# Will this change to a Trainium2 kernel pass its check?

The kernel runs 3 model parts in a row (gpt2xl, stablelm, starcoder3) on the 8 cores of one Trainium2 chip. It is written with Tile and Bass and kept as a source tree under src/, which a build step joins into one file. The check builds it, runs it in the instruction-level simulator with the race detector on, and compares the outputs with a reference. The source before the change passes.

## The change

~~~diff
--- a/src/schedule.py
+++ b/src/schedule.py
@@ -149,25 +149,26 @@
         yield Until("down1")
         yield Lock(True)
         finish = self.last_finish
-        for piece in range(2):
-            share.exchange.add(finish.store(piece))
+        share.exchange.add(finish.store(0))
         share.exchange.open()
         yield from steps
         share.exchange.push(1)
-        for piece in range(2):
-            yield from s("sum1", finish.add(piece))
-            share.exchange.push(1)
+        yield from s("sum1", finish.add(0))
+        share.exchange.push(1)
         share.exchange.close()
-        yield Lock(False)
-        yield Lock(True)
+        moves = len(store.exchange.groups[0])
+        store.exchange.add(finish.store(1))
         store.exchange.open()
         with k.nc.named_scope("out3"):
             out3.project(k, share.every, self.w3, small.rows3, self.residual3.x, store.y)
-        store.exchange.send()
-        yield Lock(False)
-        for piece in range(2):
-            finish.write(k.nc.sync, piece)
+        store.exchange.push(moves)
+        yield from s("sum1", finish.add(1))
+        store.exchange.push(1)
+        store.exchange.close()
+        yield Lock(False)
+        finish.write(k.nc.sync, 0)
         store.write(k.nc.scalar)
+        finish.write(k.nc.sync, 1)
     def second(self):
         k, s, small, heads, att = self.k, self.scoped, self.small, self.heads, self.att
         hT, vec = self.norm1.hT, self.small.first
--- a/src/starcoder3/out.py
+++ b/src/starcoder3/out.py
@@ -26,7 +26,7 @@
         for c in range(4):
             cols = slice(c * OUT_COL, (c + 1) * OUT_COL)
             moves.append(gather(self.out[:, :, cols], self.y[c * SLOT : c * SLOT + B], "R p c -> S p R c"))
-        self.exchange = Exchange(k, moves)
+        self.exchange = Exchange(k, moves, side=True)
     def write(self, queue):
         queue.dma_start(self.k.outs[2][:, :].rearrange("s (r c) -> s r c", r=CORES), self.out[:])
 def project(k, every, w, small, x, y):
~~~

## Review

The diff moves piece 1 of finish from share.exchange into store.exchange and gives store.exchange side=True. This call lists where Exchange and its side argument are defined and used: which files hold them?

~~~text
$ grep -rnE 'Exchange\(|side|class .*Exchange|\.exchange\b' src
src/starcoder3/norm.py:1:from src.common.exchange import EXCHANGE, Exchange, gather
src/starcoder3/norm.py:19:        share = self.exchange(behind)
src/starcoder3/norm.py:45:        return Exchange(self.k, [gather(self.every[:].rearrange("p r k n -> p r (k n)"), self.own[:].rearrange("p k n -> p (k n)"), "R p f -> S p R f")], behind=behind)
src/starcoder3/load.py:46:        side = k.arena.tile("turn_s", [PARTS, PARTS], BF16)
src/starcoder3/load.py:49:        v.tensor_scalar_mul(side[:, 0:half], ident[:, half:HD], cs[:, 1:2])
src/starcoder3/load.py:50:        v.tensor_scalar_mul(side[:, half:HD], ident[:, 0:half], cs[:, 1:2])
src/starcoder3/load.py:51:        v.tensor_add(self.turn[:], self.turn[:], side[:])
src/starcoder3/qkv.py:1:from src.common.exchange import Exchange, scatter
src/starcoder3/qkv.py:33:        self.exchange = Exchange(k, moves)
src/starcoder3/out.py:1:from src.common.exchange import Exchange, gather
src/starcoder3/out.py:20:        self.exchange = Exchange(k, [gather(self.every[:].rearrange("p r h b -> p r (h b)"), own[:].rearrange("p h b -> p (h b)"), "R p f -> S p R f")])
src/starcoder3/out.py:29:        self.exchange = Exchange(k, moves)
src/schedule.py:1:from src.common.exchange import EXCHANGE, SUM
src/schedule.py:83:        swap = self.swap[0].exchange(side=False, more=self.shared.moves())
src/schedule.py:98:        yield from urgent(s("ln2_0", self.norm2[0].run(self.own[0].x1, small.groups, side=False)))
src/schedule.py:135:        new.exchange.open()
src/schedule.py:137:        new.exchange.send()
src/schedule.py:153:            share.exchange.add(finish.store(piece))
src/schedule.py:154:        share.exchange.open()
src/schedule.py:156:        share.exchange.push(1)
src/schedule.py:159:            share.exchange.push(1)
src/schedule.py:160:        share.exchange.close()
src/schedule.py:163:        store.exchange.open()
src/schedule.py:166:        store.exchange.send()
src/schedule.py:187:        wait = self.swap[1].exchange(side=True).open().send()
src/schedule.py:196:        yield from urgent(s("ln2_1", self.norm2[1].run(self.own[1].x1, small.groups, side=True)))
src/schedule.py:206:    def beside(self):
src/schedule.py:222:    interleave(p.chain(), p.second(), p.beside())
src/common/sums.py:1:from src.common.exchange import Exchange, scatter
src/common/sums.py:5:    def __init__(self, k, name, groups, turns, width, side=False):
src/common/sums.py:6:        self.k, self.groups, self.turns, self.width, self.side = k, groups, turns, width, side
src/common/sums.py:8:        self.exchange = None
src/common/sums.py:12:            self.exchange = Exchange(self.k, self._moves(part), self.side).open()
src/common/sums.py:13:            self.exchange.push(t + 1)
src/common/sums.py:15:            self.exchange.push(1)
src/common/sums.py:16:            self.exchange.close()
src/common/exchange.py:17:class Exchange:
src/common/exchange.py:18:    def __init__(self, k, moves, side=False, behind=()):
src/common/exchange.py:19:        self.k, self.side, self.groups = k, side, [list(g) for g in (moves, behind) if g]
src/common/exchange.py:24:        self.block = self.k.tc.collective(replica_groups=GROUPS, shared_outs=outs, sems=len(self.groups), stream="side" if self.side else None)
(64 lines in all)
~~~

Exchange is defined at src/common/exchange.py line 17, and line 24 turns side into the stream argument of tc.collective with one semaphore per group. This call asks what add, open, push, send and close each do with moves, semaphores and groups.

~~~text
$ cat -n src/common/exchange.py | sed -n '1,75p'
1	from src.common.types import CORES
2	GROUPS = [list(range(CORES))]
3	EXCHANGE = 10000
4	SUM = 9000
5	class Move:
6	    def __init__(self, form, out, src, pattern, **sizes):
7	        self.form, self.out, self.src, self.pattern = form, out, src, pattern
8	        self.sizes = dict(sizes)
9	        if form != "repeat":
10	            self.sizes["S"] = CORES
11	    def issue(self, cc, sem):
12	        return cc.remote_dma_broadcast_einops(self.out, self.src, remote_sem=sem, sizes=self.sizes or None, **{self.form: self.pattern})
13	def gather(out, src, pattern, **sizes):
14	    return Move("repeat", out, src, pattern, **sizes)
15	def scatter(out, src, pattern, **sizes):
16	    return Move("rearrange", out, src, pattern, **sizes)
17	class Exchange:
18	    def __init__(self, k, moves, side=False, behind=()):
19	        self.k, self.side, self.groups = k, side, [list(g) for g in (moves, behind) if g]
20	    def add(self, behind):
21	        self.groups.append(list(behind))
22	    def open(self):
23	        outs = [m.out for g in self.groups for m in g]
24	        self.block = self.k.tc.collective(replica_groups=GROUPS, shared_outs=outs, sems=len(self.groups), stream="side" if self.side else None)
25	        self.cc = self.block.__enter__()
26	        self.totals, self.left = [0] * len(self.groups), [(i, m) for i, g in enumerate(self.groups) for m in g]
27	        return self
28	    def push(self, count):
29	        for _ in range(count):
30	            i, move = self.left.pop(0)
31	            self.totals[i] += move.issue(self.cc, self.cc.sems[i])
32	    def close(self):
33	        assert not self.left
34	        waits = [
35	            self.cc.wait_inc(sem, total, acquire=[m.out for m in group])
36	            for group, sem, total in zip(self.groups, self.cc.sems, self.totals)
37	        ]
38	        self.block.__exit__(None, None, None)
39	        return waits[0]
40	    def send(self):
41	        self.push(len(self.left))
42	        return self.close()
43	def exchange(k, moves, side=False):
44	    return Exchange(k, moves, side).open().send()
~~~

Line 24 opens one collective with all outs claimed and one semaphore per group. This call asks what src/schedule.py runs around these exchanges, and how steps and finish come about.

~~~text
$ cat -n src/schedule.py | sed -n '1,80p'
1	from src.common.exchange import EXCHANGE, SUM
2	from src.common.types import PARTS
3	from src.common.weave import Lock, Mark, Until, Urgent, interleave, locked, pause, urgent
4	from src.gpt2xl import attend, load, mlp, qkv
5	from src.gpt2xl.config import CHUNKS, HD
6	from src.gpt2xl.finish import Finish
7	from src.gpt2xl.ln1 import Norm1
8	from src.gpt2xl.project import Norm2, project
9	from src.gpt2xl.shared import SharedHead
10	from src.gpt2xl.swap import Swap
11	from src.small import SmallInputs
12	from src.stablelm import load as load2
13	from src.stablelm.finish import Finish as Finish2
14	from src.stablelm.mlp import Mlp as Mlp2
15	from src.stablelm.norm import Norm as NormStable
16	from src.starcoder3 import load as load3
17	from src.starcoder3 import out as out3
18	from src.starcoder3 import qkv as qkv3
19	from src.starcoder3.attend import Attend as Attend3
20	from src.starcoder3.cache import Cache
21	from src.starcoder3.norm import Norm as Norm3
22	FIRST, SECOND = CHUNKS
23	class Program:
24	    def __init__(self, k):
25	        self.k = k
26	    def scoped(self, name, stage):
27	        while True:
28	            with self.k.nc.named_scope(name):
29	                step = next(stage, None)
30	            if step is None:
31	                return
32	            yield step
33	    def start(self):
34	        k = self.k
35	        norm = self.norm1 = Norm1(k)
36	        first, own = norm.loads()
37	        k.stream.issue(*first)
38	        small = self.small = SmallInputs(k)
39	        k.stream.issue(*small.first_loads(), queue=k.nc.scalar)
40	        k.stream.issue(own)
41	        self.att = load.Attention(k)
42	        k.stream.issue(*self.att.loads())
43	        norm.prepare()
44	        self.heads = qkv.Heads(k)
45	        k.consts.masks()
46	        with k.nc.named_scope("ln1"):
47	            norm.normalize()
48	            small.first.flip()
49	            norm.flip_first(small.first)
50	            norm.flip_own(small.first)
51	        self.wo = load.Out(k)
52	        self.own = [load.OwnRows(k, c) for c in CHUNKS]
53	        self.wo.pad()
54	        k.stream.issue(*self.wo.loads()[:2], after=norm.wait)
55	        self.shared = SharedHead(k)
56	        self.shared.masks.build()
57	        self.swap = [Swap(k, c) for c in CHUNKS]
58	        for s in self.swap:
59	            s.prepare()
60	    def prepare(self):
61	        k = self.k
62	        self.norm2 = [Norm2(k, c) for c in CHUNKS]
63	        self.stable = NormStable(k)
64	        self.norm3 = Norm3(k)
65	        for n in (*self.norm2, self.stable, self.norm3):
66	            n.prepare()
67	        self.w = load.Mlp(k)
68	        self.w.pad()
69	        self.finish2 = Finish2(k)
70	        self.finish2.prepare()
71	        self.pad = qkv3.query_pad(k)
72	        self.residual3 = out3.Residual(k)
73	    def chain(self):
74	        k, s, small, heads, att = self.k, self.scoped, self.small, self.heads, self.att
75	        hT, vec = self.norm1.hT, self.small.first
76	        yield from s("qkv0", qkv.project_qk(k, FIRST, att, hT[0], heads, vec))
77	        own_h = self.shared.columns(FIRST, hT[0])
78	        yield from s("qkv0", qkv.project_v(k, FIRST, att.v, hT[0], heads, small.value_bias))
79	        yield from s("own0", self.shared.project(FIRST, own_h, att.shared, vec))
80	        yield from s("own1", self.shared.project(SECOND, self.norm1.own, att.shared, vec))
~~~

The exchange class gives one semaphore per group. This call asks what src/schedule.py lines 81 to 160 do: which streams are in use around the changed lines, and what the Lock objects guard?

~~~text
$ cat -n src/schedule.py | sed -n '81,160p'
81	        yield Urgent(True)
82	        yield from s("max0", attend.Maxima(k, heads).run(FIRST))
83	        swap = self.swap[0].exchange(side=False, more=self.shared.moves())
84	        yield Lock(True)
85	        swap.open()
86	        yield from s("mix0", attend.Mix(k, FIRST, heads, self.swap[0].sources()).run())
87	        self.wait_swap0 = swap.send()
88	        yield Lock(False)
89	        k.stream.issue(*self.wo.loads()[2:], *(o.load() for o in self.own), *self.small.later_loads(), after=self.wait_swap0)
90	        yield Urgent(False)
91	        yield Mark("swap0")
92	        yield from pause(EXCHANGE)
93	        yield from s("own0", self.shared.attend(FIRST, self.swap[0].shared[HD:PARTS, :]))
94	        yield Urgent(True)
95	        yield from s("proj0", project(k, FIRST, self.wo, self.swap[0], self.own[0]))
96	        self.small.flip()
97	        self.small.rows3.rotation()
98	        yield from urgent(s("ln2_0", self.norm2[0].run(self.own[0].x1, small.groups, side=False)))
99	        self.mlp = [mlp.Mlp(k, c, self.w, n, self.small.later) for c, n in zip(CHUNKS, self.norm2)]
100	        yield Mark("norm0")
101	        yield from pause(EXCHANGE)
102	        yield Until("swap1")
103	        self.mlp[0].prepare()
104	        yield from s("up0", self.mlp[0].up())
105	        yield Until("proj1")
106	        finish = self.finish = Finish(k, FIRST, self.own[0])
107	        yield from s("down0", self.mlp[0].down(finish.sum.turn_done))
108	        yield from pause(SUM)
109	        yield Urgent(True)
110	        yield from s("norm2", finish.add())
111	        yield from s("norm2", self.stable.run(finish.y, small, finish.store()))
112	        yield Urgent(False)
113	        self.w3, self.cache = load3.Weights(k), Cache(k)
114	        self.cache.load_keys(0, after=self.stable.wait)
115	        self.cache.load_keys(1)
116	        k.stream.issue(*self.w3.in_loads())
117	        self.w2.pad()
118	        yield from s("gate2", self.mlp2.gate_up())
119	        yield Mark("gate2")
120	        yield from s("down2", self.mlp2.down(self.finish2.sum.turn_done))
121	        finish.write(k.nc.sync)
122	        self.finish2.residual(finish.rows_of_all())
123	        yield from self.last()
124	    def last(self):
125	        k, s, small = self.k, self.scoped, self.small
126	        yield Mark("down2")
127	        yield from pause(SUM)
128	        yield Urgent(True)
129	        yield from s("norm3", self.finish2.add())
130	        yield from s("norm3", self.norm3.run(self.finish2.y, small, self.finish2.store()))
131	        self.norm3.pick()
132	        projection = qkv3.Projection(k)
133	        new = qkv3.NewRows(k, projection.own)
134	        yield Lock(True)
135	        new.exchange.open()
136	        yield from s("qkv3", projection.run(self.w3, self.norm3.h, small.rows3))
137	        new.exchange.send()
138	        yield Lock(False)
139	        yield from pause(0.9 * EXCHANGE)
140	        self.residual3.load(self.finish2.every)
141	        self.finish2.write(k.nc.sync)
142	        yield Until("keys")
143	        with k.nc.named_scope("turn3"):
144	            qkv3.turn(k, new, small.rows3, self.pad, self.cache.keys)
145	        attend3 = Attend3(k, self.pad, self.cache, new)
146	        share, store = out3.Share(k, attend3.own), out3.Store(k)
147	        steps = s("att3", attend3.run())
148	        yield next(steps)
149	        yield Until("down1")
150	        yield Lock(True)
151	        finish = self.last_finish
152	        for piece in range(2):
153	            share.exchange.add(finish.store(piece))
154	        share.exchange.open()
155	        yield from steps
156	        share.exchange.push(1)
157	        for piece in range(2):
158	            yield from s("sum1", finish.add(piece))
159	            share.exchange.push(1)
160	        share.exchange.close()
~~~

The exchange class gives one semaphore per group. This call asks what src/schedule.py lines 161 to 225 do: what second and beside run at the same time as the chain?

~~~text
$ cat -n src/schedule.py | sed -n '161,225p'
161	        yield Lock(False)
162	        yield Lock(True)
163	        store.exchange.open()
164	        with k.nc.named_scope("out3"):
165	            out3.project(k, share.every, self.w3, small.rows3, self.residual3.x, store.y)
166	        store.exchange.send()
167	        yield Lock(False)
168	        for piece in range(2):
169	            finish.write(k.nc.sync, piece)
170	        store.write(k.nc.scalar)
171	    def second(self):
172	        k, s, small, heads, att = self.k, self.scoped, self.small, self.heads, self.att
173	        hT, vec = self.norm1.hT, self.small.first
174	        self.prepare()
175	        yield from pause(EXCHANGE)
176	        self.norm1.order()
177	        yield from s("qkv1", qkv.project_qk(k, SECOND, att, hT[1], heads, vec))
178	        yield Until("swap0")
179	        k.stream.issue(*self.w.up_loads(), *self.w.down_loads())
180	        yield from s("max1", attend.Maxima(k, heads).run(SECOND))
181	        yield from s("qkv1", qkv.project_v(k, SECOND, att.v, hT[1], heads, small.value_bias))
182	        self.w.scale_bias()
183	        self.w2 = load2.Weights(k)
184	        k.stream.issue(*self.w2.in_loads()[:3])
185	        yield from s("mix1", attend.Mix(k, SECOND, heads, self.swap[1].sources()).run())
186	        yield Lock(True)
187	        wait = self.swap[1].exchange(side=True).open().send()
188	        yield Lock(False)
189	        k.stream.issue(*self.w2.in_loads()[3:], *self.w2.down_loads(), after=wait)
190	        yield Mark("swap1")
191	        yield from pause(1.6 * EXCHANGE)
192	        yield Urgent(True)
193	        yield Until("own1")
194	        yield from s("proj1", project(k, SECOND, self.wo, self.swap[1], self.own[1]))
195	        yield Mark("proj1")
196	        yield from urgent(s("ln2_1", self.norm2[1].run(self.own[1].x1, small.groups, side=True)))
197	        yield from pause(1.5 * EXCHANGE)
198	        self.mlp2 = Mlp2(k, self.w2, self.stable)
199	        self.mlp2.prepare()
200	        self.mlp[1].prepare()
201	        yield from s("up1", self.mlp[1].up())
202	        yield Until("down2")
203	        finish = self.last_finish = Finish(k, SECOND, self.own[1])
204	        yield from s("down1", self.mlp[1].down(finish.sum.turn_done, scalar_only=True))
205	        yield Mark("down1")
206	    def beside(self):
207	        k, s = self.k, self.scoped
208	        yield Urgent(True)
209	        yield Until("swap0")
210	        yield from pause(1.5 * EXCHANGE)
211	        yield from s("own1", self.shared.attend(SECOND, self.swap[1].shared[HD:PARTS, :]))
212	        yield Mark("own1")
213	        yield Until("gate2")
214	        yield from s("keys", self.cache.turn_and_load(range(6)))
215	        k.stream.issue(self.cache.value_load())
216	        yield Until("down2")
217	        k.stream.issue(*self.w3.o_loads())
218	        yield Mark("keys")
219	def run(k):
220	    p = Program(k)
221	    p.start()
222	    interleave(p.chain(), p.second(), p.beside())
~~~

src/schedule.py lines 152 to 166 show that the old code sent both pieces in share.exchange; line 204 shows that down1 feeds finish.sum. This call asks what store, add and write of src/gpt2xl/finish.py touch.

~~~text
$ cat -n src/gpt2xl/finish.py | sed -n '1,70p'
1	from src.common.exchange import gather
2	from src.common.sums import PartSum
3	from src.common.types import BF16, CORES, PARTS
4	from src.gpt2xl.config import COL
5	class Finish:
6	    def __init__(self, k, chunk, own):
7	        self.k, self.chunk, self.own, self.every = k, chunk, own, {}
8	        self.sum = PartSum(k, chunk.name("parts"), chunk.groups, chunk.turns, chunk.width, side=chunk.index == 1)
9	        self.y = k.arena.tile(chunk.name("y0"), [PARTS, chunk.width], BF16)
10	    def add(self, piece=0):
11	        yield from self.sum.add(self.y, self.own.x1, COL, piece)
12	    def store(self, piece=0):
13	        k, chunk = self.k, self.chunk
14	        every = k.nc.dram_tensor(chunk.name(f"y0_every{piece}_"), [CORES, chunk.n, chunk.groups, COL], BF16, addr_space="Shared")
15	        self.every[piece] = every
16	        cols = slice(piece * COL, (piece + 1) * COL)
17	        return [gather(every[:, :, :, :].rearrange("r j g w -> r j (g w)"), self.y[:, cols], "R (g j) w -> S R j (g w)", g=chunk.groups)]
18	    def write(self, queue, piece=0):
19	        chunk, every = self.chunk, self.every[piece]
20	        out = self.k.outs[0][chunk.start : chunk.end, :]
21	        if chunk.pieces > 1:
22	            cols = out.rearrange("t (g a w) -> t g a w", g=chunk.groups, w=COL)[:, :, piece, :]
23	            queue.dma_start(cols, every[:, :, :, :].rearrange("r j g w -> (r j) g w"))
24	            return
25	        rows = every[:, :, :, :].rearrange("r j g w -> r j (g w)")
26	        for row, first, count in chunk.ranges:
27	            at = first - chunk.start
28	            queue.dma_start(out[at : at + CORES * count, :].rearrange("(r j) c -> r j c", r=CORES), rows[:, row : row + count, :])
29	    def rows_of_all(self):
30	        return self.every[0][:, :, :, :].rearrange("r j g w -> r j (g w)")
~~~

src/schedule.py lines 152 to 170 show which exchange carried which piece, while the tiles of out3 are not yet shown. This call asks what Share, Store, Residual and project of src/starcoder3/out.py allocate, read and write.

~~~text
$ cat -n src/starcoder3/out.py | sed -n '1,75p'
1	from src.common.exchange import Exchange, gather
2	from src.common.types import ALU, BF16, CORES, PARTS, ds
3	from src.starcoder3.config import B, D, HEADS, IN, OUT_COL, OWN, PREV, QC, SEQS, SLOT
4	class Residual:
5	    def __init__(self, k):
6	        self.k, self.x = k, k.arena.tile("x3", [PARTS, OUT_COL], BF16)
7	        k.nc.gpsimd.memset(self.x[:], 0.0)
8	    def load(self, every):
9	        k, queue = self.k, self.k.nc.sync
10	        wide = k.nc.dram_tensor("x3_wide", [B, D], BF16)
11	        odd = every[0:2, 1:OWN:2, :]
12	        rows = wide[:, :].rearrange("(r j) c -> r j c", r=2)
13	        queue.dma_start(rows[:, :, 0:PREV], odd)
14	        queue.dma_start(rows[:, :, PREV:D], odd[:, :, 0 : D - PREV])
15	        for c in range(4):
16	            queue.dma_start(self.x[c * SLOT : c * SLOT + B, :], wide[:, ds(k.rank * QC + c * OUT_COL, OUT_COL)])
17	class Share:
18	    def __init__(self, k, own):
19	        self.every = k.arena.tile("mix3_every", [PARTS, CORES, HEADS, SEQS], BF16)
20	        self.exchange = Exchange(k, [gather(self.every[:].rearrange("p r h b -> p r (h b)"), own[:].rearrange("p h b -> p (h b)"), "R p f -> S p R f")])
21	class Store:
22	    def __init__(self, k):
23	        self.k = k
24	        self.y, self.out = k.arena.tile("y2_own", [PARTS, OUT_COL], BF16), k.arena.tile("y2", [B, CORES, QC], BF16)
25	        moves = []
26	        for c in range(4):
27	            cols = slice(c * OUT_COL, (c + 1) * OUT_COL)
28	            moves.append(gather(self.out[:, :, cols], self.y[c * SLOT : c * SLOT + B], "R p c -> S p R c"))
29	        self.exchange = Exchange(k, moves)
30	    def write(self, queue):
31	        queue.dma_start(self.k.outs[2][:, :].rearrange("s (r c) -> s r c", r=CORES), self.out[:])
32	def project(k, every, w, small, x, y):
33	    nc = k.nc
34	    mix = k.arena.tile("mix3_t", [PARTS, HEADS, SLOT], BF16)
35	    nc.vector.memset(mix[:, :, B:SLOT], 0.0)
36	    nc.vector.tensor_copy(mix[:, :, 0:B].rearrange("p h (r b) -> p r h b", r=CORES), every[:])
37	    ps = k.arena.acc()
38	    for h in range(HEADS + 1):
39	        for c in range(4):
40	            out, cols = ps[c * SLOT : (c + 1) * SLOT, 0:OUT_COL], slice(c * OUT_COL, (c + 1) * OUT_COL)
41	            if h < HEADS:
42	                nc.tensor.matmul(out, mix[:, h, :], w.out_rows(h)[:, cols], start=h == 0, stop=False)
43	            else:
44	                nc.tensor.matmul(out, small.ones[:], small.row(IN, QC)[:, cols], start=False, stop=True)
45	    nc.vector.tensor_tensor(y[:], ps[:, 0:OUT_COL], x[:], ALU.add)
~~~

src/schedule.py line 158 calls finish.add for each piece, and line 204 hands turn_done of its sum to down1. This call asks how src/common/sums.py opens and closes its own exchanges and in which stream.

~~~text
$ cat -n src/common/sums.py | sed -n '1,60p'
1	from src.common.exchange import Exchange, scatter
2	from src.common.types import BF16, CORES, PARTS
3	from src.common.weave import Lock, pe
4	class PartSum:
5	    def __init__(self, k, name, groups, turns, width, side=False):
6	        self.k, self.groups, self.turns, self.width, self.side = k, groups, turns, width, side
7	        self.parts = k.arena.tile(name, [PARTS, CORES, width], BF16)
8	        self.exchange = None
9	    def turn_done(self, part, t):
10	        if t == self.turns - 2:
11	            yield Lock(True)
12	            self.exchange = Exchange(self.k, self._moves(part), self.side).open()
13	            self.exchange.push(t + 1)
14	        elif t == self.turns - 1:
15	            self.exchange.push(1)
16	            self.exchange.close()
17	            yield Lock(False)
18	    def _moves(self, part):
19	        pattern = "R (S p) (g c) -> S (g p) R c"
20	        return [scatter(self.parts[t :: self.turns], part[:, t, :], pattern, g=self.groups) for t in range(self.turns)]
21	    def add(self, out, more, columns, piece=0):
22	        k, nc, a = self.k, self.k.nc, piece * columns
23	        ps = k.arena.acc()
24	        for r in range(CORES):
25	            nc.tensor.matmul(ps[:, 0:columns], k.consts.ident[:], self.parts[:, r, a : a + columns], start=r == 0, stop=r == CORES - 1)
26	        nc.vector.tensor_add(out[:, a : a + columns], ps[:, 0:columns], more[:, a : a + columns])
27	        yield pe(columns, CORES), 0
~~~

Line 24 of src/common/exchange.py passes shared_outs, sems and stream to tc.collective. This call asks where collectives and their semaphore and stream bookkeeping sit in lib/concourse/tile.py.

~~~text
$ grep -rnE collective lib/concourse/tile.py
(library or docs, not printed)
~~~

The grep pointed to lib/concourse/tile.py lines 604 to 679 for the issue order of collectives, tokens and slot waits. This call asks what orders two collectives in different streams.

~~~text
$ cat -n lib/concourse/tile.py | sed -n '600,679p'
(library or docs, not printed)
~~~

Lines 612 to 627 of lib/concourse/tile.py say that, on each ring slot it takes, a ready signal first waits out whatever any stream has announced there up to then; slots that the previous collective with its token settled are excepted. The Lock semantics in src/common/weave.py have not been printed, and the change removes a release between the two exchanges. This call asks what src/common/weave.py does when Lock is held over a yielded step and when it is released.

~~~text
$ cat -n src/common/weave.py | sed -n '35,79p'
35	def turn(thread, marks, lock):
36	    while True:
37	        if thread["wants"]:
38	            if lock and lock[0] is not thread:
39	                return None
40	            lock[:] = [thread]
41	            thread["wants"] = False
42	        step = next(thread["stage"], None)
43	        if step is None:
44	            thread["done"] = True
45	            return None
46	        if isinstance(step, Until):
47	            if step.name not in marks:
48	                thread["until"] = step.name
49	                return None
50	        elif isinstance(step, Mark):
51	            marks.add(step.name)
52	        elif isinstance(step, Urgent):
53	            thread["urgent"] = step.flag
54	        elif isinstance(step, Lock):
55	            thread["wants"] = step.flag
56	            if not step.flag:
57	                assert lock[0] is thread
58	                lock.clear()
59	        else:
60	            return step
61	def interleave(*threads):
62	    now, marks, lock = 0, set(), []
63	    state = [dict(stage=t, ready=0, until=None, urgent=False, done=False, wants=False) for t in threads]
64	    while state:
65	        free = [s for s in state if (s["until"] is None or s["until"] in marks) and not (s["wants"] and lock)]
66	        assert free, [s["until"] for s in state]
67	        ready = [s for s in free if s["ready"] <= now]
68	        if not ready:
69	            now = min(s["ready"] for s in free)
70	            continue
71	        pick = next((s for s in ready if s["urgent"]), ready[0])
72	        pick["until"] = None
73	        step = turn(pick, marks, lock)
74	        if pick["done"]:
75	            state.remove(pick)
76	        elif step:
77	            now += step[0]
78	            pick["ready"] = now + step[1]
79	    return now
~~~

The weave print showed a held Lock blocks threads that want it, and the chain has passed keys and down1. The body that orders a slot across streams was not read; that point stays open. What does the check give for the changed kernel?

## Verdict

1. The change moves y0_every1 from share.exchange to store.exchange, puts store.exchange on the side stream and traces finish.add(1) after out3.project. Before, both exchanges had the default token and so one Pool order.
2. Counts: exchange.py lines 24 to 37 give each group its own semaphore, total and acquire. moves is 4, then one push for piece 1, so left is empty at close. finish.write(1) and store.write follow that close.
3. Data: project reads share.every, which share.close acquired; y2_own waits for project and piece 1 for its add. Share needs nothing from store, so no cycle of data exists.
4. Lock: it stays held, but second traces nothing after Mark("down1") and beside nothing after Mark("keys"), and the chain has waited for both marks.
5. The weightiest risk is the side ready signal on Pool without the default token. The ordering body was not read, so a deadlock there stays open. The documentation at lines 625 to 627 of lib/concourse/tile.py describes that wait on its slots across streams, so it likely holds.

Forecast: passes.

## The check

~~~text
tile_stack_gpt2xl_stablelm_starcoder3.py: 42 modules, 2088 lines
Relative error of output 0 in the simulator: 3.961e-03
Relative error of output 1 in the simulator: 5.584e-03
Relative error of output 2 in the simulator: 6.183e-03
1 passed
~~~

## What the pass rests on

The run passed; the forecast was right, though the body of the cross-stream slot wait stayed unread. The change now leaves y0_every1 to the second wait of store.exchange.close, lines 34 to 37 of exchange.py. This call asks where lib/concourse defines remote_wait_inc and its checks on an empty acquire list.

~~~text
$ grep -rnE 'def remote_wait_inc|data_deps_only|names no buffer|acquire_for_writing' lib/concourse/bass_core_rust.pyi
(library or docs, not printed)
~~~

The run passed, and the second wait of store.exchange.close is the candidate for the guard of y0_every1. This call asks which lines of src pass side=True or a behind group, so that a patch confined to src/schedule.py touches this exchange and no other.

~~~text
$ grep -rnE 'store\.exchange|side=True|finish\.write|behind=' src
src/starcoder3/norm.py:45:        return Exchange(self.k, [gather(self.every[:].rearrange("p r k n -> p r (k n)"), self.own[:].rearrange("p k n -> p (k n)"), "R p f -> S p R f")], behind=behind)
src/starcoder3/out.py:29:        self.exchange = Exchange(k, moves, side=True)
src/schedule.py:121:        finish.write(k.nc.sync)
src/schedule.py:159:        moves = len(store.exchange.groups[0])
src/schedule.py:160:        store.exchange.add(finish.store(1))
src/schedule.py:161:        store.exchange.open()
src/schedule.py:164:        store.exchange.push(moves)
src/schedule.py:166:        store.exchange.push(1)
src/schedule.py:167:        store.exchange.close()
src/schedule.py:169:        finish.write(k.nc.sync, 0)
src/schedule.py:171:        finish.write(k.nc.sync, 1)
src/schedule.py:188:        wait = self.swap[1].exchange(side=True).open().send()
src/schedule.py:197:        yield from urgent(s("ln2_1", self.norm2[1].run(self.own[1].x1, small.groups, side=True)))
src/common/exchange.py:18:    def __init__(self, k, moves, side=False, behind=()):
src/gpt2xl/ln1.py:91:        self.wait = exchange(k, [gather(self.every[:].rearrange("p r k n -> p r (k n)"), self.own[:].rearrange("p k n -> p (k n)"), "R p f -> S p R f")], side=True)
src/stablelm/norm.py:59:        ], behind=behind)
~~~

The stub at bass_core_rust.pyi line 350 gives only the signature of remote_wait_inc, with acquire lists, so it does not tell whether an empty one is refused; the src grep shows store.exchange.close at line 167 of src/schedule.py and finish.write(1) at line 171. Does the kernel fail once the second wait acquires a slice of y2 in place of y0_every1?

The second wait of store.exchange.close (src/common/exchange.py lines 34 to 37) carries acquire for y0_every1, which the change moved from share.exchange to this exchange. It orders finish.write(1) on the sync queue (src/schedule.py line 171) behind the arrivals of all peers' piece 1. The patch leaves the sends and the count but names a slice of y2 as the acquired buffer. The read of y0_every1 then has no wait for the peers' writes, so it should race with them.

~~~diff
--- a/src/schedule.py
+++ b/src/schedule.py
@@ -164,6 +164,7 @@
         store.exchange.push(moves)
         yield from s("sum1", finish.add(1))
         store.exchange.push(1)
+        store.exchange.groups[1] = store.exchange.groups[0][:1]
         store.exchange.close()
         yield Lock(False)
         finish.write(k.nc.sync, 0)
~~~

The build succeeds and the simulator's race detector stops with a data race (RaceCondition) between a peer's remote write of y0_every1 and the sync-queue read in finish.write(1).

~~~text
tile_stack_gpt2xl_stablelm_starcoder3.py: 42 modules, 2089 lines
E   concourse.bass_interp.WorkerRaceCondition: Worker process crashed during simulation: 1 (exit code 1), 2 (exit code 1), 3 (exit code 1), 5 (exit code 1), 7 (exit code 1), 8 (exit code 1)
E   Worker 1 raised bass_rust.RaceCondition: Multi-core race on y0_every1_1: prior op issued by core 1, current op issued by core 0 (detected on core 0)
E   READ(y0_every1_1) without proper synchronization with prior op WRITE(y0_every1_1) that updates collective_0_88 to 52, but this READ only waited on collective_0_88 >= 48. The current op is SDMA packets on HWDGE queue of SP (qSPDynamicHW) engines 0,1,2,3,4,5,6,7,8,9,10,11,12,13,14,15 (#139 on engine 0).
E   Prior Instruction I-3503 :  PL RemoteDMABroadcastHostgenTriggerAnt wait:S[DVE_88]>=335 out=[dt.bfloat16@y0_every1_1_set:[[1, 1], [1, 409600]]] in=[dt.bfloat16@y01_2767_set+400:[[800, 128], [1, 400]]] contiguous_bytes=800 remote_sem=113 remote_sem_name=collective_0_88 local_sem_update=SyncUpdate(sync_type='semaphore', id=126, ant_name='DMAHOSTGEN1_88', update_mode='sem-add-imm', update_value=16, update_reg=None) src_stride_d=0 src_stride_i=16777216 src_stride_j=262144 dst_stride_s=102400 dst_stride_i=800 dst_stride_j=1600 dim_i=2 dim_j=64 dst_shared=True cce=0 cce_dtype=0 replica_group_size=8 port_peer_only=False  layer=timed_kernel
E   Current Instruction I-3508 :  SP DMACopy wait:S[DMAHOSTGEN0_88]>=208 out=[dt.bfloat16@out_0_set+410000:[[800, 1024], [1, 400]]] in=[dt.bfloat16@y0_every1_1_set:[[400, 1024], [1, 400]]] queue=qSPDynamicHW mode=Copy oob_is_err=True cce_op=AluOpType.bypass single_packet=False ant_dge_precooked=False  update:S[DMAHW0_88]+=16 layer=timed_kernel
E   Prior WRITE AP: PhysicalAccessPattern(ap=[[800, 64], [400, 2], [1, 400]], offset=51200, dtype=dt.bfloat16, dynamic_ap_info=None, memref='y0_every1_1', memsetref='y0_every1_1_set', shape_register=None, bass_ap=None)
E   Current READ AP: PhysicalAccessPattern(ap=[[400, 1024], [1, 400]], offset=0, dtype=dt.bfloat16, dynamic_ap_info=None, memref='y0_every1_1', memsetref='y0_every1_1_set', shape_register=None, bass_ap=None)
E   Shadow view of prior WRITE:2858
E   Shadow view of current READ:2885
E   Prior Instruction Traceback:
E     File "test_sim_stack_gpt2xl_stablelm_starcoder3.py", line 1161, in test_tile_stack_gpt2xl_stablelm_starcoder3
E       _rtest()
E     File "test_sim_stack_gpt2xl_stablelm_starcoder3.py", line 867, in test_tile_stack_gpt2xl_stablelm_starcoder3
E       _ret = tile_stack_gpt2xl_stablelm_starcoder3_kernel(tc, ins, outs)
E     File "src/main.py:14, in tile_stack_gpt2xl_stablelm_starcoder3_kernel
E       schedule__run(k)
E     File "src/schedule.py:224, in schedule__run
E       common_weave__interleave(p.chain(), p.second(), p.beside())
E     File "src/common/weave.py:73, in common_weave__interleave
E       step = common_weave__turn(pick, marks, lock)
E     File "src/common/weave.py:42, in common_weave__turn
E       step = next(thread["stage"], None)
E     File "src/schedule.py:123, in chain
E       yield from self.last()
E     File "src/schedule.py:166, in last
E       store.exchange.push(1)
E     File "src/common/exchange.py:31, in push
E       self.totals[i] += move.issue(self.cc, self.cc.sems[i])
E     File "src/common/exchange.py:12, in issue
E       return cc.remote_dma_broadcast_einops(self.out, self.src, remote_sem=sem, sizes=self.sizes or None, **{self.form: self.pattern})
E     File "concourse/tile.py", line 989, in remote_dma_broadcast_einops
E     File "concourse/bass.py", line 830, in remote_dma_broadcast_einops
E   Current Instruction Traceback:
E     File "test_sim_stack_gpt2xl_stablelm_starcoder3.py", line 1161, in test_tile_stack_gpt2xl_stablelm_starcoder3
E       _rtest()
E     File "test_sim_stack_gpt2xl_stablelm_starcoder3.py", line 867, in test_tile_stack_gpt2xl_stablelm_starcoder3
E       _ret = tile_stack_gpt2xl_stablelm_starcoder3_kernel(tc, ins, outs)
E     File "src/main.py:14, in tile_stack_gpt2xl_stablelm_starcoder3_kernel
...
E     File "src/gpt2xl/finish.py:23, in write
E       queue.dma_start(cols, every[:, :, :, :].rearrange("r j g w -> (r j) g w"))
E   caused by RuntimeError: in instruction I-3508: OpDebugInfo(OpDebugInfoData { op_name: None, tensorizer_id: None, filename: Some("tile_stack_gpt2xl_stablelm_starcoder3.py"), lineno: Some(368), bass_funcname: Some("gpt2xl_finish__Finish.write"), kernel_name: Some("test_tile_stack_gpt2xl_stablelm_starcoder3:timed_kernel"), 
E   (The other workers' errors are in this exception's `raised`, and on stderr.)
1 failed
~~~

## Why

In the changed kernel, src/schedule.py adds piece 1 of finish to store.exchange as its second group. Exchange.close in src/common/exchange.py then traces a wait with that group's own semaphore and total and names y0_every1 in acquire, ahead of finish.write(k.nc.sync, 1). The failing run kept the sends and the count but acquired a slice of y2 instead. It ended in a RaceCondition on core 0: the SP queue's read of y0_every1_1 had waited only for collective_0_88 >= 48, while core 1's write updates it to 52. The runs do not isolate the side stream or the Lock held across both exchanges. In the source before the change and in the version that passed, the exchange carrying y0_every1 acquired it at close before finish.write read it; with that acquire replaced, the read raced.

Read before the verdict: src/common/exchange.py:1-75, src/schedule.py:1-80, src/schedule.py:81-160, src/schedule.py:161-225, src/gpt2xl/finish.py:1-70, src/starcoder3/out.py:1-75, src/common/sums.py:1-60, lib/concourse/tile.py:600-679, src/common/weave.py:35-79.
